# Will this change to a Trainium2 kernel pass its check?

The kernel runs 3 model parts in a row (loftr, wavlm, wan) on the 8 cores of one Trainium2 chip. It is written with Tile and Bass and kept as a source tree under src/, which a build step joins into one file. The check builds it, runs it in the instruction-level simulator with the race detector on, and compares the outputs with a reference. The source before the change passes.

## The change

~~~diff
--- a/src/common/fmnorm.py
+++ b/src/common/fmnorm.py
@@ -1,12 +1,13 @@
 from src.common.arena import Buf
 from src.common.kernel import ACT, ALU, BF16, F32, P
-def plan(name, kt, t, stage):
-    return [
+def plan(name, kt, t, stage, early=False):
+    out = [
         Buf(f"{name}_xb", (P, kt, t), BF16, stage, stage),
         Buf(f"{name}_c", (P, kt, t), F32, stage, stage),
         Buf(f"{name}_sq", (P, kt, t), BF16, stage, stage),
         Buf(f"{name}_r", (P, t), F32, stage, stage),
     ]
+    return out + ([Buf(f"{name}_g", (P, kt, t), F32, stage, stage)] if early else [])
 def feature_sum(k, src, what):
     kt, t = src.shape[1], src.shape[2]
     ps = k.banks.tile([P, t], F32, what)
@@ -22,6 +23,14 @@
     k.nc.scalar.activation(out=out, in_=out, func=ACT.Exp, scale=-0.5)
 def by_tile(h):
     return [h[:, i, :] for i in range(h.shape[1])]
+def by_half(h):
+    return [h[:, s, :] for s in halves(h.shape[1])]
+def folded_bias(k, weights, n, kt, shift, bias, out):
+    ps = k.spare.tile([P, n], F32, "folded")
+    for c in range(n):
+        for i in range(kt):
+            k.nc.tensor.matmul(ps[:, c : c + 1], weights(c, i), shift[:, i : i + 1], start=i == 0, stop=i == kt - 1)
+    k.nc.vector.tensor_tensor(out=out, in0=ps[:], in1=bias, op=ALU.add)
 def halves(kt):
     return slice(0, kt // 2), slice(kt // 2, kt)
 def layernorm(k, name, x, out, eps, gain=None, bias=None, xb=None, wide=None, fill=()):
@@ -39,10 +48,21 @@
         mean = across(total[:], kt // 2)
         nc.vector.scalar_tensor_tensor(out=c[:, s, :], in0=mean, scalar=-1.0 / n, in1=x[:, s, :], op0=ALU.mult, op1=ALU.add)
         nc.scalar.activation(out=sq[:, s, :], in_=c[:, s, :], func=ACT.Square)
+    if gain is not None and bias is None:
+        g = k.tile(f"{name}_g")
+        for s in halves(kt):
+            nc.vector.tensor_tensor(out=g[:, s, :], in0=c[:, s, :], in1=down(gain[:, s], t), op=ALU.mult)
     total = feature_sum(k, sq[:], "sqs")
     for work in fill[1:]:
         work()
     inv_root(k, r[:], total[:], n, eps)
+    if gain is not None and bias is None:
+        for s, half in zip(halves(kt), out):
+            nc.vector.tensor_tensor(out=half, in0=g[:, s, :], in1=across(r[:], kt // 2), op=ALU.mult)
+        if wide is not None:
+            nc.vector.tensor_tensor(out=c[:], in0=g[:], in1=across(r[:], kt), op=ALU.mult)
+            nc.vector.tensor_tensor(out=wide[0], in0=c[:], in1=down(wide[1], t), op=ALU.add)
+        return
     if gain is None:
         for s in halves(kt):
             nc.vector.tensor_tensor(out=out[:, s, :], in0=c[:, s, :], in1=across(r[:], kt // 2), op=ALU.mult)
@@ -51,6 +71,4 @@
         ci, one = c[:, i, :], slice(i, i + 1)
         nc.vector.scalar_tensor_tensor(out=ci, in0=ci, scalar=gain[:, one], in1=r[:], op0=ALU.mult, op1=ALU.mult)
         nc.scalar.activation(out=out[i], in_=ci, func=ACT.Identity, bias=bias[:, one])
-    if wide is not None:
-        nc.vector.tensor_tensor(out=wide[0], in0=c[:], in1=down(wide[1], t), op=ALU.add)
 
--- a/src/loftr/mlp.py
+++ b/src/loftr/mlp.py
@@ -5,11 +5,11 @@
 def up(k, cols):
     wup, pre, x1 = (k.tile(n) for n in ("l_wup", "l_pre", "l_x1"))
     hid, _ = tokenmlp.hidden(k, "l_hid", HIDDEN // P, OWN)
-    h = [k.tile(f"l_h2{i}")[:] for i in range(KT)]
+    h = [k.tile(f"l_h2{i}")[:, j, :] for i in (0, 1) for j in range(KT // 2)]
     k.nc.vector.tensor_tensor(out=x1[:], in0=x1[:], in1=down(cols["b_mdown"], OWN), op=ALU.add)
     weights = lambda n: [tokenmlp.cols(wup, i, n) for i in range(KT)]
-    steps = tokenmlp.gelu_steps(k, pre, hid, cols["b_mup"])
-    tokenmlp.project(k, "l_up", weights, h, HIDDEN // P, OWN, steps, [(pre, {0, 1}), *((t, {1}, g) for g, t in enumerate(hid)), (cols.cols, {0})])
+    steps = tokenmlp.gelu_steps(k, pre, hid, k.tile("l_bup"))
+    tokenmlp.project(k, "l_up", weights, h, HIDDEN // P, OWN, steps, [(pre, {0, 1}), *((t, {1}, g) for g, t in enumerate(hid)), (k.tile("l_bup"), {0})])
 def down_and_add(k):
     wdn, x1, y, every = (k.tile(n) for n in ("l_wdn", "l_x1", "l_y", "l_yall"))
     _, moving = tokenmlp.hidden(k, "l_hid", HIDDEN // P, OWN)
--- a/src/loftr/plan.py
+++ b/src/loftr/plan.py
@@ -26,7 +26,9 @@
         Buf("l_got", (WIDE, 8, OWN), BF16, "l.attn", "l.proj"),
         Buf("l_wo", (WIDE, 8, KT * P), BF16, "start", "l.proj"),
         Buf("l_x1", (P, KT, OWN), F32, "l.proj", "l.mlp"),
-        *(Buf(f"l_h2{i}", (P, OWN), BF16, "l.proj", "l.mlp") for i in range(KT)),
+        *(Buf(f"l_h2{i}", (P, KT // 2, OWN), BF16, "l.proj", "l.mlp") for i in (0, 1)),
+        Buf("l_shift", (P, KT), BF16, "l.proj", "l.proj"),
+        Buf("l_bup", (P, HIDDEN // P), F32, "l.proj", "l.mlp"),
         Buf("l_wup", (P, KT, HIDDEN), BF16, "start", "l.mlp"),
         Buf("l_wdn", (P, HIDDEN // P, KT * P), BF16, "l.proj", "l.mlp"),
         Buf("l_pre", (P, HIDDEN // P, OWN), F32, "l.mlp", "l.mlp"),
@@ -34,7 +36,7 @@
         Buf("l_y", (P, KT, HEAD), BF16, "l.mlp", "w.qkv"),
         Buf("l_yall", (P, KT, OWN), BF16, "l.mlp", "n.up"),
     ]
-    b += tokennorm.plan("l_ln", TILES, "l.norm") + attend.plan("l", TILES, D, "l.attn") + fmnorm.plan("l_ln2", KT, OWN, "l.proj")
+    b += tokennorm.plan("l_ln", TILES, "l.norm") + attend.plan("l", TILES, D, "l.attn") + fmnorm.plan("l_ln2", KT, OWN, "l.proj", early=True)
     b += collect.plan("l", OWN, KT, "n.up", "n.out")
     return b + vectors.plan("l", 64, "first", "l.norm", "l.mlp")
 def x_rows(i):
--- a/src/loftr/project.py
+++ b/src/loftr/project.py
@@ -1,10 +1,14 @@
 from src.common import fmnorm, tokenmlp
 from src.common.kernel import P
-from src.loftr.config import EPS, KT, OWN
+from src.loftr.config import EPS, HIDDEN, KT, OWN
+def fold(k, cols):
+    shift, w = k.tile("l_shift"), k.tile("l_wup")
+    k.nc.vector.tensor_copy(out=shift[:], in_=cols["b_m"])
+    fmnorm.folded_bias(k, lambda c, i: tokenmlp.cols(w, i, c), HIDDEN // P, KT, shift, cols["b_mup"], k.tile("l_bup")[:])
 def run(k, cols, fill=()):
     got, wo, x1 = k.tile("l_got"), k.tile("l_wo"), k.tile("l_x1")
     weights = lambda n: [wo[:, r, n * P : (n + 1) * P] for r in range(8)]
     moving = [got[:, r, :] for r in range(8)]
     tokenmlp.project(k, "l_o", weights, moving, KT, OWN, [tokenmlp.adding(k, x1, k.tile("l_res"))], [(x1, {0}), (k.tile("l_res"), {0})])
-    fmnorm.layernorm(k, "l_ln2", x1[:], [k.tile(f"l_h2{i}")[:] for i in range(KT)], EPS, cols["g_m"], cols["b_m"], fill=fill)
+    fmnorm.layernorm(k, "l_ln2", x1[:], [k.tile(f"l_h2{i}")[:] for i in (0, 1)], EPS, cols["g_m"], fill=fill)
 
--- a/src/schedule.py
+++ b/src/schedule.py
@@ -65,7 +65,8 @@
     headsplit.value_row(k, "w_bv", k.ins["wavlm_b_v"], w_plan.D)
     k.stream.at("l.proj", sent)
     l_norm.residual(k, cols)
-    warm(k, 12, flat(k.tile("l_send")))
+    l_project.fold(k, cols)
+    warm(k, 8)
     l_project.run(k, cols, fill=[lambda: warm(k, 5), lambda: warm(k, 8)])
     enter(k, "l.mlp")
     l_mlp.up(k, cols)
@@ -90,7 +91,8 @@
     enter(k, "w.proj", sent)
     n_modulation.silu(k, k.n_cols.turn())
     tables(k)
-    warm(k, 11, flat(k.tile("w_send")))
+    w_project.fold(k, cols)
+    warm(k, 9)
     sent = w_project.run(k, cols, fill=[lambda: warm(k, 5), lambda: warm(k, 8)])
     enter(k, "w.mlp", sent)
     n_memory.turn(k)
@@ -128,19 +130,20 @@
     barrier(k)
     n_project.run(k, cols)
     enter(k, "n.query", k.mark)
-    n_queries.run(k, cols, fill=lambda: warm(k, 3))
+    n_queries.run(k, cols)
     enter(k, "n.cross")
     n_cross.run(k)
     enter(k, "n.co")
     sent = n_output.run(k, cols, fill=[lambda: warm(k, 5), lambda: warm(k, 8)])
     enter(k, "n.up")
     k.index_on_scalar()
+    n_output.fold(k, cols)
     l_output.output(k)
     w_output.output(k)
     l_output.store_output(k, sent)
     w_output.store_output(k, sent)
     warm(k, 30)
-    splitmlp.up(k, n_mlp.SPLIT, cols["b_up"])
+    splitmlp.up(k, n_mlp.SPLIT, k.tile("n_bup")[:])
     n_mlp.last_residual(k)
     enter(k, "n.down")
     splitmlp.down(k, n_mlp.SPLIT)
--- a/src/wan/cross.py
+++ b/src/wan/cross.py
@@ -3,7 +3,7 @@
 from src.common.order import pulse, warm
 from src.wan.config import GROUP, HEADS, MEM, OWN
 def run(k):
-    nc, q, ck, cv = k.nc, k.tile("n_cq"), k.tile("n_ck"), k.tile("n_cv")
+    nc, q, ck, cv, root = k.nc, k.tile("n_cq"), k.tile("n_ck"), k.tile("n_cv"), k.tile("n_cqr")
     top, total, p, pt, mix = (k.tile(n) for n in ("n_cmax", "n_csum", "n_cp", "n_cpT", "n_cmix"))
     pairs = HEADS // 2
     for a in range(0, pairs, 2):
@@ -16,9 +16,10 @@
         pulse(k)
         pulse(k)
         nc.vector.reduce_max(out=top[:, a : a + 2], in_=ps[:], axis=AX.X, negate=True)
+        nc.vector.tensor_scalar(out=top[:, a : a + 2], in0=top[:, a : a + 2], scalar1=root[:], scalar2=None, op0=ALU.mult)
         for i in (0, 1):
             one = slice(a + i, a + i + 1)
-            nc.scalar.activation(out=p[:, a + i, :], in_=ps[:, i, :], func=ACT.Exp, bias=top[:, one], accum_out=total[:, one])
+            nc.scalar.activation(out=p[:, a + i, :], in_=ps[:, i, :], func=ACT.Exp, scale=root[:], bias=top[:, one], accum_out=total[:, one])
             nc.vector.reciprocal(out=total[:, one], in_=total[:, one])
             nc.vector.tensor_scalar(out=p[:, a + i, :], in0=p[:, a + i, :], scalar1=total[:, one], scalar2=None, op0=ALU.mult)
         ps = k.banks.tile([P, 2, 2, P], BF16, "cpT")
--- a/src/wan/output.py
+++ b/src/wan/output.py
@@ -5,11 +5,15 @@
 from src.wan.mlp import SPLIT
 from src.wan.modulation import GAIN2, derived, mod
 from src.wan.queries import from_blocks
+def fold(k, cols):
+    shift, w = k.tile("n_shift2"), k.tile("n_wup")
+    k.nc.vector.tensor_copy(out=shift[:], in_=mod(k, SHIFT2))
+    fmnorm.folded_bias(k, lambda c, i: tokenmlp.cols(w, i, c), SPLIT.tiles, KT, shift, cols["b_up"], k.tile("n_bup")[:])
 def run(k, cols, fill=()):
     mix, x1, x2 = k.tile("n_cmix"), k.tile("n_x1"), k.tile("n_x2")
     k.nc.gpsimd.tensor_tensor(out=x1[:], in0=x1[:], in1=down(cols["b_co"], OWN), op=ALU.add)
     moving = [mix[:, i, :] for i in range(KT)]
     tokenmlp.project(k, "n_co", from_blocks(k, "n_wco"), moving, KT, OWN, [tokenmlp.adding(k, x2, x1)], [(x2, {0}), (x1, {0})])
-    fmnorm.layernorm(k, "n_ln2", x2[:], fmnorm.by_tile(k.tile("n_h")), EPS, derived(k, GAIN2), mod(k, SHIFT2), fill=fill)
+    fmnorm.layernorm(k, "n_ln2", x2[:], fmnorm.by_half(k.tile("n_h")), EPS, derived(k, GAIN2), fill=fill)
     return splitmlp.gather(k, SPLIT, k.tile("n_h"))
 
--- a/src/wan/plan.py
+++ b/src/wan/plan.py
@@ -82,7 +82,7 @@
         Buf("n_cqraw", (P, KT, OWN), F32, "n.proj", "n.cross"),
         Buf("n_cqsq", (P, KT, OWN), BF16, "n.proj", "n.cross"),
         Buf("n_cqgain", (P, KT), F32, "n.proj", "n.cross"),
-        Buf("n_cqr", (P, OWN), F32, "n.proj", "n.cross"),
+        Buf("n_cqr", (P, 1), F32, "n.proj", "n.cross"),
         Buf("n_cq", (P, KT, OWN), BF16, "n.proj", "n.cross"),
         Buf("n_cmax", (P, pairs), F32, "n.cross", "n.cross"),
         Buf("n_csum", (P, pairs), F32, "n.cross", "n.cross"),
@@ -91,11 +91,13 @@
         Buf("n_cmix", (P, KT, OWN), BF16, "n.cross", "n.co"),
         Buf("n_x2", (P, KT, OWN), F32, "n.co", "n.out"),
         Buf("n_h", (P, KT, OWN), BF16, "n.co", "n.up"),
+        Buf("n_shift2", (P, KT), BF16, "n.up", "n.up"),
+        Buf("n_bup", (P, SPLIT.tiles), F32, "n.up", "n.up"),
         Buf("n_y", (P, KT, OWN), BF16, "n.out", "n.out"),
         Buf("n_ysum", (P, KT, OWN), F32, "n.out", "n.out"),
     ] + shared()
 def shared():
-    norms = fmnorm.plan("n_ln1", HALF, OWN, "w.norm") + fmnorm.plan("n_ln2", KT, OWN, "n.co")
+    norms = fmnorm.plan("n_ln1", HALF, OWN, "w.norm") + fmnorm.plan("n_ln2", KT, OWN, "n.co", early=True)
     outputs = [b for j, n in enumerate(PARTS) for b in collect.plan(f"n{j}", OWN, n, "n.down", "n.out")]
     return norms + splitmlp.plan(SPLIT, "n.proj", "n.co", "n.up", "n.down", "n.out") + outputs
 def buffers():
--- a/src/wan/queries.py
+++ b/src/wan/queries.py
@@ -1,19 +1,19 @@
 from src.common import fmnorm, tokenmlp
-from src.common.fmnorm import across, down, feature_sum, inv_root
-from src.common.kernel import ALU
+from src.common.fmnorm import down, inv_root
+from src.common.kernel import ALU, F32, P
 from src.wan.config import BLOCKS, EPS, F, KT, OWN, SCALE
 def from_blocks(k, name):
     blocks, per = [k.tile(f"{name}{i}") for i in range(BLOCKS)], KT // BLOCKS
     return lambda n: [tokenmlp.cols(blocks[n // per], i, n % per) for i in range(KT)]
-def run(k, cols, fill):
-    raw, sq, r, q = (k.tile(n) for n in ("n_cqraw", "n_cqsq", "n_cqr", "n_cq"))
-    total = feature_sum(k, sq[:], "cq")
-    fill()
+def run(k, cols):
+    nc, raw, sq, r, q = k.nc, *(k.tile(n) for n in ("n_cqraw", "n_cqsq", "n_cqr", "n_cq"))
     gain = k.tile("n_cqgain")
-    k.nc.vector.tensor_scalar(out=gain[:], in0=cols["g_cqn"], scalar1=SCALE, scalar2=None, op0=ALU.mult)
+    nc.vector.tensor_scalar(out=gain[:], in0=cols["g_cqn"], scalar1=SCALE, scalar2=None, op0=ALU.mult)
     for s in fmnorm.halves(KT):
-        k.nc.vector.tensor_tensor(out=raw[:, s, :], in0=raw[:, s, :], in1=down(gain[:, s], OWN), op=ALU.mult)
-    inv_root(k, r[:], total[:], F, EPS)
-    for s in fmnorm.halves(KT):
-        k.nc.vector.tensor_tensor(out=q[:, s, :], in0=raw[:, s, :], in1=across(r[:], KT // 2), op=ALU.mult)
+        nc.vector.tensor_tensor(out=q[:, s, :], in0=raw[:, s, :], in1=down(gain[:, s], OWN), op=ALU.mult)
+    ps = k.spare.tile([P, 1], F32, "cq")
+    for odd in (0, 1):
+        for i in range(KT):
+            nc.tensor.matmul(ps[odd * OWN : (odd + 1) * OWN, :], sq[:, i, :], k.consts.ones[:, 0:1], start=i == 0, stop=i == KT - 1)
+    inv_root(k, r[:], ps[:], F, EPS)
 
--- a/src/wavlm/mlp.py
+++ b/src/wavlm/mlp.py
@@ -4,7 +4,7 @@
 from src.wavlm.config import EPS, SPLIT
 def run(k, cols, late):
     x2, x3 = k.tile("w_x2"), k.tile("w_x3")
-    splitmlp.up(k, SPLIT, cols["b_up"])
+    splitmlp.up(k, SPLIT, k.tile("w_bup")[:])
     tables(k)
     trigger = splitmlp.down(k, SPLIT, late)
     for _, span, ps in splitmlp.sums(k, SPLIT):
--- a/src/wavlm/plan.py
+++ b/src/wavlm/plan.py
@@ -24,6 +24,8 @@
         Buf("w_wo", (WIDE, 8, KT * P), BF16, "w.qkv", "w.proj"),
         Buf("w_res", (P, KT, OWN), F32, "w.qkv", "w.proj"),
         Buf("w_both", (P, KT), F32, "w.proj", "w.proj"),
+        Buf("w_shift", (P, KT), BF16, "w.proj", "w.proj"),
+        Buf("w_bup", (P, SPLIT.tiles), F32, "w.proj", "w.mlp"),
         Buf("w_x1", (P, KT, OWN), F32, "w.proj", "w.proj"),
         Buf("w_x2", (P, KT, OWN), F32, "w.proj", "w.mlp"),
         Buf("w_h", (P, KT, OWN), BF16, "w.proj", "w.mlp"),
@@ -31,7 +33,7 @@
         Buf("w_y", (P, KT, OWN), BF16, "w.norm", "n.up"),
     ]
     b += splitmlp.plan(SPLIT, "w.qkv", "w.proj", "w.mlp", "w.mlp", "w.mlp")
-    b += attend.plan("w", TILES, D, "w.attn") + softmax.plan("w", TILES, BLOCK, "w.attn") + fmnorm.plan("w_ln1", KT, OWN, "w.proj")
+    b += attend.plan("w", TILES, D, "w.attn") + softmax.plan("w", TILES, BLOCK, "w.attn") + fmnorm.plan("w_ln1", KT, OWN, "w.proj", early=True)
     b += fmnorm.plan("w_ln2", KT, OWN, "w.norm") + collect.plan("w", OWN, KT, "n.up", "n.out")
     return b + vectors.plan("w", 72, "l.proj", "w.qkv", "w.norm")
 def hankel(k, tile):
--- a/src/wavlm/project.py
+++ b/src/wavlm/project.py
@@ -2,6 +2,10 @@
 from src.common.fmnorm import down
 from src.common.kernel import ALU, P
 from src.wavlm.config import EPS, KT, OWN, SPLIT
+def fold(k, cols):
+    shift, w = k.tile("w_shift"), k.tile("w_wup")
+    k.nc.vector.tensor_copy(out=shift[:], in_=cols["b_a"])
+    fmnorm.folded_bias(k, lambda c, i: tokenmlp.cols(w, i, c), SPLIT.tiles, KT, shift, cols["b_up"], k.tile("w_bup")[:])
 def residual(k, cols):
     k.nc.vector.tensor_tensor(out=k.tile("w_res")[:], in0=k.tile("l_y")[:], in1=down(cols["b_o"], OWN), op=ALU.add)
 def run(k, cols, *others, fill=()):
@@ -10,6 +14,6 @@
     weights = lambda n: [wo[:, r, n * P : (n + 1) * P] for r in range(8)]
     moving = [got[:, r, :] for r in range(8)]
     tokenmlp.project(k, "w_o", weights, moving, KT, OWN, [tokenmlp.adding(k, x1, k.tile("w_res"))], [(x1, {0}), (k.tile("w_res"), {0})])
-    fmnorm.layernorm(k, "w_ln1", x1[:], fmnorm.by_tile(k.tile("w_h")), EPS, cols["g_a"], cols["b_a"], wide=(k.tile("w_x2")[:], both), fill=fill)
+    fmnorm.layernorm(k, "w_ln1", x1[:], fmnorm.by_half(k.tile("w_h")), EPS, cols["g_a"], wide=(k.tile("w_x2")[:], both), fill=fill)
     return splitmlp.gather(k, SPLIT, k.tile("w_h"), *others)
 
~~~

## Review

The change adds folded_bias on k.spare and new tiles in several stages. How does src/schedule.py order the stages?

~~~text
$ cat -n src/schedule.py | sed -n '1,80p'
1	from contextlib import ExitStack
2	from src.common import consts, headsplit, splitmlp
3	from src.common.arena import MAIN, SPARE, Arena, Banks
4	from src.common.exchange import Exchange
5	from src.common.kernel import Kernel
6	from src.common.order import barrier, enter, flat, pulse, tables, warm
7	from src.common.pipeline import Pipeline
8	from src.common.stream import Stream
9	from src.loftr import attention as l_attention
10	from src.loftr import mlp as l_mlp
11	from src.loftr import norm as l_norm
12	from src.loftr import output as l_output
13	from src.loftr import plan as l_plan
14	from src.loftr import project as l_project
15	from src.wan import attention as n_attention
16	from src.wan import cross as n_cross
17	from src.wan import entry as n_entry
18	from src.wan import memory as n_memory
19	from src.wan import mlp as n_mlp
20	from src.wan import modulation as n_modulation
21	from src.wan import output as n_output
22	from src.wan import plan as n_plan
23	from src.wan import project as n_project
24	from src.wan import queries as n_queries
25	from src.wan import rope as n_rope
26	from src.wan import weights as n_weights
27	from src.wavlm import attention as w_attention
28	from src.wavlm import mlp as w_mlp
29	from src.wavlm import output as w_output
30	from src.wavlm import plan as w_plan
31	from src.wavlm import project as w_project
32	STAGES = ["first", "start", "l.norm", "l.qkv", "l.attn", "l.proj", "l.mlp"]
33	STAGES += ["w.qkv", "w.attn", "w.proj", "w.mlp", "w.norm"]
34	STAGES += ["n.qkv", "n.rope", "n.attn", "n.proj", "n.query", "n.cross", "n.co", "n.up", "n.down", "n.out"]
35	def run(tc, ins, outs):
36	    with ExitStack() as stack:
37	        k = Kernel(tc, ins, outs)
38	        bufs = consts.plan("first", "n.out") + l_plan.buffers() + w_plan.buffers() + n_plan.buffers()
39	        k.arena = Arena(k, bufs, STAGES, stack)
40	        k.banks, k.spare = Banks(k.arena, MAIN, "main"), Banks(k.arena, SPARE, "spare")
41	        k.stream = Stream(k, l_plan.loads() + w_plan.loads() + n_plan.loads())
42	        k.exchange, k.pipeline = Exchange(k), Pipeline(k, len(MAIN))
43	        loftr(k)
44	        wavlm(k)
45	        wan(k)
46	        k.stream.check()
47	def loftr(k):
48	    k.consts = consts.Consts(k)
49	    k.stream.at("first")
50	    tables(k)
51	    k.consts.load(k)
52	    k.l_cols = cols = l_plan.columns(k)
53	    headsplit.value_row(k, "l_bv", k.ins["loftr_b_v"], l_plan.D)
54	    warm(k, 20)
55	    enter(k, "start")
56	    enter(k, "l.norm")
57	    l_norm.run(k, cols, lambda: [pulse(k) for _ in range(3)])
58	    enter(k, "l.qkv")
59	    l_attention.project(k, cols)
60	    k.arena.enter("l.attn")
61	    sent = l_attention.run(k)
62	    barrier(k)
63	    k.arena.enter("l.proj")
64	    k.w_cols = w_plan.columns(k)
65	    headsplit.value_row(k, "w_bv", k.ins["wavlm_b_v"], w_plan.D)
66	    k.stream.at("l.proj", sent)
67	    l_norm.residual(k, cols)
68	    warm(k, 12, flat(k.tile("l_send")))
69	    l_project.run(k, cols, fill=[lambda: warm(k, 5), lambda: warm(k, 8)])
70	    enter(k, "l.mlp")
71	    l_mlp.up(k, cols)
72	    warm(k, 6)
73	    l_mlp.down_and_add(k)
74	    k.sent = l_output.hand_over(k)
75	    tables(k)
76	def wavlm(k):
77	    barrier(k)
78	    k.arena.enter("w.qkv")
79	    cols = k.w_cols.turn()
80	    k.stream.at("w.qkv", k.sent)
~~~

How does src/common/arena.py place the SBUF tiles and rotate the PSUM banks?

~~~text
$ cat -n src/common/arena.py | sed -n '1,80p'
1	from dataclasses import dataclass
2	from concourse import bass, mybir
3	from src.common.kernel import BF16, F32
4	BANK_BYTES = 2048
5	MAIN, SPARE = range(0, 6), range(6, 8)
6	SBUF_BYTES = 204 * 1024
7	SIZES = {F32: 4, BF16: 2, mybir.dt.int32: 4}
8	@dataclass
9	class Buf:
10	    name: str
11	    shape: tuple
12	    dtype: object
13	    born: str
14	    dies: str
15	    offset: int = -1
16	    @property
17	    def bytes(self):
18	        n = SIZES[self.dtype]
19	        for d in self.shape[1:]:
20	            n *= d
21	        return (n + 31) // 32 * 32
22	def first_fit(bufs, at):
23	    done = []
24	    for b in bufs:
25	        rivals = [d for d in done if at[d.born] <= at[b.dies] and at[b.born] <= at[d.dies]]
26	        spots = [0] + sorted(d.offset + d.bytes for d in rivals)
27	        b.offset = next(s for s in spots if all(s + b.bytes <= d.offset or d.offset + d.bytes <= s for d in rivals))
28	        done.append(b)
29	    return max(b.offset + b.bytes for b in done)
30	def place(bufs, stages):
31	    at = {s: i for i, s in enumerate(stages)}
32	    assert all(at[b.born] <= at[b.dies] for b in bufs), [b for b in bufs if at[b.born] > at[b.dies]]
33	    area = lambda b: b.bytes * (at[b.dies] - at[b.born] + 1)
34	    keys = [lambda b: -b.bytes, lambda b: -area(b), lambda b: (-(b.bytes // 8192), at[b.born]), lambda b: (-(b.bytes // 8192), -at[b.dies])]
35	    orders = [sorted(bufs, key=key) for key in keys]
36	    best = min(range(len(orders)), key=lambda i: first_fit(orders[i], at))
37	    peak = first_fit(orders[best], at)
38	    assert peak <= SBUF_BYTES, f"the plan needs {peak} bytes"
39	    return peak
40	class Arena:
41	    def __init__(self, k, bufs, stages, stack):
42	        names = [b.name for b in bufs]
43	        assert len(set(names)) == len(names), [n for n in names if names.count(n) > 1]
44	        self.peak = place(bufs, stages)
45	        self.bufs, self.tiles, self.stages, self.now = {b.name: b for b in bufs}, {}, list(stages), 0
46	        self.pool = stack.enter_context(k.tc.tile_pool(name="arena", bufs=1))
47	        self.psum = stack.enter_context(k.tc.tile_pool(name="banks", bufs=1, space=bass.MemoryType.PSUM))
48	    def enter(self, stage):
49	        at = self.stages.index(stage)
50	        assert at >= self.now, f"{stage} comes ahead of {self.stages[self.now]}"
51	        self.now = at
52	    def tile(self, name):
53	        b = self.bufs[name]
54	        assert self.stages.index(b.born) <= self.now <= self.stages.index(b.dies), f"{self.stages[self.now]}: {b}"
55	        if name not in self.tiles:
56	            self.tiles[name] = self.pool.tile(list(b.shape), b.dtype, name=name, tag=name, offset=b.offset)
57	        return self.tiles[name]
58	class Banks:
59	    def __init__(self, arena, banks, label):
60	        self.arena, self.banks, self.label, self.n = arena, list(banks), label, 0
61	    def tile(self, shape, dtype=F32, what="ps"):
62	        bank = self.banks[self.n % len(self.banks)]
63	        self.n += 1
64	        name = f"{self.label}_{what}_{self.n}"
65	        return self.arena.psum.tile(list(shape), dtype, name=name, tag=name, offset=bank * BANK_BYTES)
~~~

Those lines showed that the placement is first fit by stage life and that the spare tiles rotate over two banks at fixed offsets. What do the current bodies of feature_sum, inv_root and layernorm in src/common/fmnorm.py do?

~~~text
$ cat -n src/common/fmnorm.py | sed -n '1,60p'
1	from src.common.arena import Buf
2	from src.common.kernel import ACT, ALU, BF16, F32, P
3	def plan(name, kt, t, stage):
4	    return [
5	        Buf(f"{name}_xb", (P, kt, t), BF16, stage, stage),
6	        Buf(f"{name}_c", (P, kt, t), F32, stage, stage),
7	        Buf(f"{name}_sq", (P, kt, t), BF16, stage, stage),
8	        Buf(f"{name}_r", (P, t), F32, stage, stage),
9	    ]
10	def feature_sum(k, src, what):
11	    kt, t = src.shape[1], src.shape[2]
12	    ps = k.banks.tile([P, t], F32, what)
13	    for i in range(kt):
14	        k.nc.tensor.matmul(ps[:], k.consts.ones, src[:, i, :], start=i == 0, stop=i == kt - 1)
15	    return ps
16	def across(row, kt):
17	    return row.unsqueeze(1).to_broadcast([row.shape[0], kt, row.shape[1]])
18	def down(cols, t):
19	    return cols.unsqueeze(2).to_broadcast([cols.shape[0], cols.shape[1], t])
20	def inv_root(k, out, total, n, eps):
21	    k.nc.scalar.activation(out=out, in_=total, func=ACT.Ln, scale=1.0 / n, bias=k.consts.scalar[eps])
22	    k.nc.scalar.activation(out=out, in_=out, func=ACT.Exp, scale=-0.5)
23	def by_tile(h):
24	    return [h[:, i, :] for i in range(h.shape[1])]
25	def halves(kt):
26	    return slice(0, kt // 2), slice(kt // 2, kt)
27	def layernorm(k, name, x, out, eps, gain=None, bias=None, xb=None, wide=None, fill=()):
28	    nc, (kt, t) = k.nc, x.shape[1:]
29	    n = kt * P
30	    c, sq, r = (k.tile(f"{name}_{s}") for s in ("c", "sq", "r"))
31	    if xb is None:
32	        xb = k.tile(f"{name}_xb")[:]
33	        for s in halves(kt):
34	            nc.scalar.copy(out=xb[:, s, :], in_=x[:, s, :])
35	    total = feature_sum(k, xb, "sum")
36	    for work in fill[:1]:
37	        work()
38	    for s in halves(kt):
39	        mean = across(total[:], kt // 2)
40	        nc.vector.scalar_tensor_tensor(out=c[:, s, :], in0=mean, scalar=-1.0 / n, in1=x[:, s, :], op0=ALU.mult, op1=ALU.add)
41	        nc.scalar.activation(out=sq[:, s, :], in_=c[:, s, :], func=ACT.Square)
42	    total = feature_sum(k, sq[:], "sqs")
43	    for work in fill[1:]:
44	        work()
45	    inv_root(k, r[:], total[:], n, eps)
46	    if gain is None:
47	        for s in halves(kt):
48	            nc.vector.tensor_tensor(out=out[:, s, :], in0=c[:, s, :], in1=across(r[:], kt // 2), op=ALU.mult)
49	        return
50	    for i in range(kt):
51	        ci, one = c[:, i, :], slice(i, i + 1)
52	        nc.vector.scalar_tensor_tensor(out=ci, in0=ci, scalar=gain[:, one], in1=r[:], op0=ALU.mult, op1=ALU.mult)
53	        nc.scalar.activation(out=out[i], in_=ci, func=ACT.Identity, bias=bias[:, one])
54	    if wide is not None:
55	        nc.vector.tensor_tensor(out=wide[0], in0=c[:], in1=down(wide[1], t), op=ALU.add)
~~~

The next matter is the life of n_wup and w_wup: what stages does src/common/splitmlp.py give them, and who reads them?

~~~text
$ cat -n src/common/splitmlp.py | sed -n '1,80p'
1	from dataclasses import dataclass
2	from src.common.arena import Buf
3	from src.common.exchange import gathering, scattering
4	from src.common.kernel import ACT, BF16, CORES, F32, P
5	from src.common.pipeline import Group
6	@dataclass
7	class Split:
8	    name: str
9	    kt: int
10	    tiles: int
11	    own: int
12	    sends: int
13	    parts: tuple
14	    @property
15	    def per(self):
16	        return self.kt // self.sends
17	    def cuts(self):
18	        return [(j, sum(self.parts[:j]), n) for j, n in enumerate(self.parts)]
19	def plan(s, loads, gather, up, down, sums):
20	    t = CORES * s.own
21	    out = [
22	        *(Buf(f"{s.name}_hT{i}", (P, CORES, s.per, s.own), BF16, gather, up) for i in range(s.sends)),
23	        Buf(f"{s.name}_wup", (P, s.kt, s.tiles * P), BF16, loads, up),
24	        Buf(f"{s.name}_wdn", (P, s.tiles, s.kt * P), BF16, loads, down),
25	    ]
26	    out += [Buf(f"{s.name}_hid{i}", (P, t), BF16, up, down) for i in range(s.tiles)]
27	    for kind in ("part", "got"):
28	        out += [Buf(f"{s.name}_{kind}{j}", (P, CORES, n, s.own), BF16, down, sums) for j, _, n in s.cuts()]
29	    return out
30	def gather(k, s, h, *others):
31	    every = [k.tile(f"{s.name}_hT{i}")[:] for i in range(s.sends)]
32	    pieces = [gathering(every[i], h[:, i * s.per : (i + 1) * s.per, :], "R p k c -> S p R k c") for i in range(s.sends)]
33	    return k.exchange.together(*pieces, *others)
34	def up(k, s, bias):
35	    h, w = [k.tile(f"{s.name}_hT{i}") for i in range(s.sends)], k.tile(f"{s.name}_wup")
36	    banks = [k.banks.tile([P, CORES, s.own], F32, "up") for _ in range(s.tiles)]
37	    one = lambda i, t: (banks[t][:], w[:, i, t * P : (t + 1) * P], h[i // s.per][:, :, i % s.per, :])
38	    hid = [k.tile(f"{s.name}_hid{t}") for t in range(s.tiles)]
39	    def gelu(t):
40	        ps = banks[t][:].rearrange("p r c -> p (r c)")
41	        return "scalar", [lambda: k.nc.scalar.activation(out=hid[t][:], in_=ps, func=ACT.Gelu_apprx_tanh, bias=bias[:, t : t + 1])]
42	    tail = s.kt // 3
43	    order = [(i, t) for i in range(s.kt - tail) for t in range(s.tiles)]
44	    order += [(i, t) for t in range(s.tiles) for i in range(s.kt - tail, s.kt)]
45	    uses = [(tile, {0}, t) for t, tile in enumerate(hid)] + [(bias.tensor, {0})]
46	    groups = [Group(banks[t], [one(i, t) for i in range(s.kt)]) for t in range(s.tiles)]
47	    k.pipeline.run(f"{s.name}_up", groups, [gelu], uses, [(t, i) for i, t in order])
48	def down(k, s, late=None):
49	    w, hid = k.tile(f"{s.name}_wdn"), [k.tile(f"{s.name}_hid{t}") for t in range(s.tiles)]
50	    with k.exchange.round([k.tile(f"{s.name}_got{j}")[:] for j, _, _ in s.cuts()] + ([late[0]] if late else [])) as r:
51	        for j, a, m in s.cuts():
52	            part, got = k.tile(f"{s.name}_part{j}"), k.tile(f"{s.name}_got{j}")
53	            banks = [k.banks.tile([P, CORES, s.own], F32, "down") for _ in range(m)]
54	            flat = lambda c: banks[c][:].rearrange("p s c -> p (s c)")
55	            operands = lambda c: [(flat(c), w[:, i, (a + c) * P : (a + c + 1) * P], hid[i][:]) for i in range(s.tiles)]
56	            groups = [Group(banks[c], operands(c)) for c in range(m)]
57	            k.pipeline.run(f"{s.name}_down{j}", groups, [narrowing(k, part, banks)], [(part, {0})])
58	            r.send(scattering(got[:], part[:], "R p S n c -> S p R n c"))
59	        trigger = r.cc.last_trigger
60	        if late:
61	            r.send(late[1]())
62	    return trigger
63	def narrowing(k, part, banks):
64	    def step(c):
65	        engine = "scalar" if c % 2 else "vector"
66	        copy = k.nc.scalar.copy if c % 2 else k.nc.vector.tensor_copy
67	        return engine, [lambda: copy(out=part[:, :, c, :], in_=banks[c][:])]
68	    return step
69	def sums(k, s):
70	    for j, a, n in s.cuts():
71	        got, ps = k.tile(f"{s.name}_got{j}"), k.banks.tile([P, n, s.own], F32, "sum")
72	        for r in range(CORES):
73	            k.nc.tensor.matmul(ps[:], k.consts.eye, got[:, r], start=r == 0, stop=r == CORES - 1)
74	        yield j, slice(a, a + n), ps
~~~

The lives of the weights depend on the stage names passed in. The later lines of src/wan/plan.py hold the shared tiles and the loads. In which stage is n_wup loaded?

~~~text
$ cat -n src/wan/plan.py | sed -n '81,150p'
81	        *(Buf(f"n_x1b{j}", (P, m, OWN), BF16, "n.proj", "n.proj") for j, (_, m) in enumerate(chunks(KT, tokenmlp.per_bank(OWN)))),
82	        Buf("n_cqraw", (P, KT, OWN), F32, "n.proj", "n.cross"),
83	        Buf("n_cqsq", (P, KT, OWN), BF16, "n.proj", "n.cross"),
84	        Buf("n_cqgain", (P, KT), F32, "n.proj", "n.cross"),
85	        Buf("n_cqr", (P, OWN), F32, "n.proj", "n.cross"),
86	        Buf("n_cq", (P, KT, OWN), BF16, "n.proj", "n.cross"),
87	        Buf("n_cmax", (P, pairs), F32, "n.cross", "n.cross"),
88	        Buf("n_csum", (P, pairs), F32, "n.cross", "n.cross"),
89	        Buf("n_cp", (P, pairs, MEM), BF16, "n.cross", "n.cross"),
90	        Buf("n_cpT", (P, pairs, 2, P), BF16, "n.cross", "n.cross"),
91	        Buf("n_cmix", (P, KT, OWN), BF16, "n.cross", "n.co"),
92	        Buf("n_x2", (P, KT, OWN), F32, "n.co", "n.out"),
93	        Buf("n_h", (P, KT, OWN), BF16, "n.co", "n.up"),
94	        Buf("n_y", (P, KT, OWN), BF16, "n.out", "n.out"),
95	        Buf("n_ysum", (P, KT, OWN), F32, "n.out", "n.out"),
96	    ] + shared()
97	def shared():
98	    norms = fmnorm.plan("n_ln1", HALF, OWN, "w.norm") + fmnorm.plan("n_ln2", KT, OWN, "n.co")
99	    outputs = [b for j, n in enumerate(PARTS) for b in collect.plan(f"n{j}", OWN, n, "n.down", "n.out")]
100	    return norms + splitmlp.plan(SPLIT, "n.proj", "n.co", "n.up", "n.down", "n.out") + outputs
101	def buffers():
102	    return early() + attention() + tail() + vectors.plan("n", 104, "w.qkv", "w.proj", "n.out")
103	def mod_slice(k, group):
104	    n = MODS[group] * P
105	    return bass.ds(k.pid * n + (2 * F if group else 0), n)
106	def mod_columns(k, tile, group):
107	    return [(tile[:], k.ins["wan_w_mod"][:, mod_slice(k, group)].rearrange("(kt p) c -> p kt c", p=P))]
108	def loads():
109	    def rows(name):
110	        return lambda k, t: [(t[:], k.ins[name].rearrange("(kt p) c -> p kt c", p=P))]
111	    def block(name, i):
112	        n = F // BLOCKS
113	        return lambda k, t: [(t[:], k.ins[name].rearrange("(kt p) c -> p kt c", p=P)[:, :, i * n : (i + 1) * n])]
114	    def head_columns(i):
115	        return lambda k, t: headsplit.head_rows(t[:], k.ins["wan_w_o"][:, i * F // 2 : (i + 1) * F // 2], D)
116	    def trig(k, t):
117	        return [(t[:, i], k.ins[f"wan_{c}"].rearrange("(n p) c -> p n c", p=P)) for i, c in enumerate(("cos", "sin"))]
118	    def up_columns(k, t):
119	        k.nc.vector.memset(t[:, :, UP:], 0.0)
120	        return [(t[:, :, 0:UP], k.ins["wan_w_up"].rearrange("(kt p) c -> p kt c", p=P))]
121	    def down_rows(k, t):
122	        k.nc.vector.memset(t[:, len(UP_TILES) - 1, :], 0.0)
123	        return [(t[0:n, i, :], k.ins["wan_w_down"][a : a + n, :]) for i, (a, n) in enumerate(UP_TILES)]
124	    def half_of_rows(i):
125	        n = HALF * P
126	        return lambda k, t: headsplit.weight_pieces(k, t, D, *(k.ins[f"wan_w_{c}"][i * n : (i + 1) * n, :] for c in "qkv"))
127	    return [
128	        Load("n_mem", lambda k, t: [(t[:], k.ins["wan_mem"][:, :])]),
129	        Load("n_wck", rows("wan_w_ck")),
130	        Load("n_wmod0", lambda k, t: mod_columns(k, t, 0)),
131	        Load("n_wraw0", half_of_rows(0)),
132	        Load("n_wraw1", half_of_rows(1)),
133	        Load("n_wcv", rows("wan_w_cv")),
134	        Load("n_trig", trig),
135	        Load("n_wmod1", lambda k, t: mod_columns(k, t, 1)),
136	        *(Load(f"n_woA{i}", head_columns(i)) for i in (0, 1)),
137	        Load("n_woB", lambda k, t: headsplit.shared_rows(t[:], k.ins["wan_w_o"], D)),
138	        *(Load(f"n_wcq{i}", block("wan_w_cq", i)) for i in range(BLOCKS)),
139	        *(Load(f"n_wco{i}", block("wan_w_co", i)) for i in range(BLOCKS)),
140	        Load("n_wup", up_columns),
141	        Load("n_wdn", down_rows),
142	    ]
143	def columns(k):
144	    i = k.ins
145	    parts = [("cond", whole(i["wan_cond"].rearrange("o f -> (o f)")))]
146	    parts += [(c, whole(i[f"wan_{c}"])) for c in ("b_o", "b_cq", "g_cqn", "b_co", "b_down", "b_up", "b_ck", "g_ckn")]
147	    parts += [(f"b_mod{g}", [(0, MODS[g] * P, i["wan_b_mod"][mod_slice(k, g)])]) for g in (0, 1)]
148	    parts += [(c, headsplit.columns(k, i[f"wan_{c}"], D, "q")) for c in ("b_q", "b_k", "g_qn", "g_kn")]
149	    return vectors.Columns(k, "n", parts)
~~~

n_wup is born in n.proj, ahead of the fold in n.up. Hazards: the n_wup read, bank reuse, new tiles beside others, and the pipeline waits on bias tiles. Who else reads the h tiles, the bias columns and the SHIFT2 columns?

~~~text
$ grep -rnE 'l_h2|w_h\b|"n_h"|n_cqr|n_cqraw|n_cq\b|b_mup|b_up|b_m"|b_a"|SHIFT2|GAIN2|w_both|l_wup|w_wup|n_wup|_bup' src
src/main.py:13:    spec |= {"wan_w_up": (None, ALL), "wan_b_up": (ALL,)}
src/main.py:15:    spec |= {"wavlm_w_up": (None, ALL), "wavlm_b_up": (ALL,), "wavlm_w_down": (ALL, None), "wavlm_pos_bias": (PAIR, None)}
src/wan/queries.py:9:    raw, sq, r, q = (k.tile(n) for n in ("n_cqraw", "n_cqsq", "n_cqr", "n_cq"))
src/wan/cross.py:6:    nc, q, ck, cv = k.nc, k.tile("n_cq"), k.tile("n_ck"), k.tile("n_cv")
src/wan/config.py:13:SHIFT1, SCALE1, GATE1, SHIFT2, SCALE2, GATE2 = range(6)
src/wan/output.py:4:from src.wan.config import EPS, KT, OWN, SHIFT2
src/wan/output.py:6:from src.wan.modulation import GAIN2, derived, mod
src/wan/output.py:13:    fmnorm.layernorm(k, "n_ln2", x2[:], fmnorm.by_tile(k.tile("n_h")), EPS, derived(k, GAIN2), mod(k, SHIFT2), fill=fill)
src/wan/output.py:14:    return splitmlp.gather(k, SPLIT, k.tile("n_h"))
src/wan/project.py:16:    res, gated, x1, raw, sq = (k.tile(n) for n in ("n_res", "n_gated", "n_x1", "n_cqraw", "n_cqsq"))
src/wan/plan.py:82:        Buf("n_cqraw", (P, KT, OWN), F32, "n.proj", "n.cross"),
src/wan/plan.py:85:        Buf("n_cqr", (P, OWN), F32, "n.proj", "n.cross"),
src/wan/plan.py:86:        Buf("n_cq", (P, KT, OWN), BF16, "n.proj", "n.cross"),
src/wan/plan.py:93:        Buf("n_h", (P, KT, OWN), BF16, "n.co", "n.up"),
src/wan/plan.py:140:        Load("n_wup", up_columns),
src/wan/plan.py:146:    parts += [(c, whole(i[f"wan_{c}"])) for c in ("b_o", "b_cq", "g_cqn", "b_co", "b_down", "b_up", "b_ck", "g_ckn")]
src/wan/modulation.py:18:GAIN1, GAIN2, BIAS1, BIAS2 = range(4)
src/wan/modulation.py:25:    k.nc.vector.tensor_scalar(out=derived(k, GAIN2), in0=mod(k, SCALE2), scalar1=1.0, scalar2=None, op0=ALU.add)
src/wavlm/mlp.py:7:    splitmlp.up(k, SPLIT, cols["b_up"])
src/wavlm/mlp.py:14:    fmnorm.layernorm(k, "w_ln2", k.tile("w_x3")[:], fmnorm.by_tile(k.tile("w_y")), EPS, cols["g_m"], cols["b_m"], fill=fill)
src/wavlm/project.py:8:    got, wo, x1, both = k.tile("w_got"), k.tile("w_wo"), k.tile("w_x1"), k.tile("w_both")[:]
src/wavlm/project.py:9:    k.nc.vector.tensor_tensor(out=both, in0=cols["b_a"], in1=cols["b_down"], op=ALU.add)
src/wavlm/project.py:13:    fmnorm.layernorm(k, "w_ln1", x1[:], fmnorm.by_tile(k.tile("w_h")), EPS, cols["g_a"], cols["b_a"], wide=(k.tile("w_x2")[:], both), fill=fill)
src/wavlm/project.py:14:    return splitmlp.gather(k, SPLIT, k.tile("w_h"), *others)
src/wavlm/plan.py:26:        Buf("w_both", (P, KT), F32, "w.proj", "w.proj"),
src/wavlm/plan.py:29:        Buf("w_h", (P, KT, OWN), BF16, "w.proj", "w.mlp"),
src/wavlm/plan.py:52:    return out + [Load("w_wup", rows("wavlm_w_up")), Load("w_wdn", rows("wavlm_w_down"))]
src/wavlm/plan.py:55:    parts = [(c, whole(i[f"wavlm_{c}"])) for c in ("b_o", "g_a", "b_a", "b_up", "b_down", "g_m", "b_m")]
src/schedule.py:98:    warm(k, 8, flat(k.tile("w_h"), 384))
src/schedule.py:143:    splitmlp.up(k, n_mlp.SPLIT, cols["b_up"])
src/loftr/norm.py:27:    g, b = cols["g_a"], cols["b_a"]
src/loftr/mlp.py:6:    wup, pre, x1 = (k.tile(n) for n in ("l_wup", "l_pre", "l_x1"))
src/loftr/mlp.py:8:    h = [k.tile(f"l_h2{i}")[:] for i in range(KT)]
src/loftr/mlp.py:11:    steps = tokenmlp.gelu_steps(k, pre, hid, cols["b_mup"])
src/loftr/project.py:9:    fmnorm.layernorm(k, "l_ln2", x1[:], [k.tile(f"l_h2{i}")[:] for i in range(KT)], EPS, cols["g_m"], cols["b_m"], fill=fill)
src/loftr/plan.py:29:        *(Buf(f"l_h2{i}", (P, OWN), BF16, "l.proj", "l.mlp") for i in range(KT)),
src/loftr/plan.py:30:        Buf("l_wup", (P, KT, HIDDEN), BF16, "start", "l.mlp"),
src/loftr/plan.py:50:        Load("l_wup", rows("loftr_w_mup")),
src/loftr/plan.py:55:    parts = [(c, whole(i[f"loftr_{c}"])) for c in ("g_a", "b_a", "b_o", "g_m", "b_m", "b_mup", "b_mdown")]
~~~

How does src/common/pipeline.py wait for operands, bias tiles and PSUM banks inside its sections?

~~~text
$ cat -n src/common/pipeline.py | sed -n '1,80p'
1	from collections import Counter
2	from dataclasses import dataclass
3	@dataclass
4	class Group:
5	    ps: object
6	    matmuls: list
7	    shared: bool = False
8	class Pipeline:
9	    def __init__(self, k, depth):
10	        self.k, self.depth, self.sems = k, depth, {}
11	    def sem(self, *key):
12	        if key not in self.sems:
13	            self.sems[key] = self.k.tc.alloc_semaphore("pipe_" + "_".join(map(str, key)))
14	        return self.sems[key]
15	    def run(self, name, groups, steps, uses, order=None, frees=0, needs=None):
16	        nc, counts, at = self.k.nc, Counter(), []
17	        for g in range(len(groups)):
18	            row = []
19	            for s, step in enumerate(steps):
20	                if (work := step(g)) is None:
21	                    continue
22	                engine, makers = work
23	                counts[s, engine] += 1
24	                row.append((engine, self.sem(s, engine), counts[s, engine], makers))
25	            at.append(row)
26	        matmuls = [m for group in groups for m in group.matmuls]
27	        done = {(self.sem("pe"), len(groups)): whole(ap for m in matmuls for ap in m[1:])}
28	        for (s, engine), n in counts.items():
29	            banks = [g.ps[:] for g in groups] if s == frees else []
30	            done[self.sem(s, engine), n] = banks + [u[0][:] for u in uses if s in u[1] and len(u) == 2]
31	        for tile, of, g in (u for u in uses if len(u) == 3):
32	            for s in of:
33	                done.setdefault(at[g][s][1:3], []).append(tile[:])
34	        with self.k.tc.tile_critical(name=name, done=done) as self.k.mark:
35	            self._fill(groups, order, [row[frees][1:3] for row in at], {m: at[g][s][1:3] for m, (g, s) in (needs or {}).items()})
36	            for beat in range(len(groups) + len(steps) - 1):
37	                for s, g in ((s, beat - s) for s in reversed(range(len(steps))) if 0 <= beat - s < len(groups) and s < len(at[beat - s])):
38	                    engine, sem, _, makers = at[g][s]
39	                    before = (self.sem("pe"), g + 1) if s == 0 else at[g][s - 1][1:3]
40	                    getattr(nc, engine).wait_ge(*before)
41	                    for make in makers[:-1]:
42	                        make()
43	                    makers[-1]().then_inc(sem, 1)
44	    def _fill(self, groups, order, free, needs):
45	        assert order is None or len(groups) <= self.depth
46	        for g, i in order or [(g, i) for g, group in enumerate(groups) for i in range(len(group.matmuls))]:
47	            if i == 0 and g >= self.depth:
48	                self.k.nc.tensor.wait_ge(*free[g - self.depth])
49	            if (g, i) in needs:
50	                self.k.nc.tensor.wait_ge(*needs[g, i])
51	            (out, lhsT, rhs), end = groups[g].matmuls[i], i == len(groups[g].matmuls) - 1
52	            one = self.k.nc.tensor.matmul(out, lhsT, rhs, start=i == 0, stop=end, skip_group_check=groups[g].shared)
53	            if end:
54	                one.then_inc(self.sem("pe"), 1)
55	def whole(aps):
56	    return [tensor[:] for tensor in {ap.tensor.name: ap.tensor for ap in aps}.values()]
~~~

The pipeline is driven by src/common/tokenmlp.py as the change itself shows. What do project, cols, gelu_steps and adding in that file take and index?

~~~text
$ cat -n src/common/tokenmlp.py | sed -n '1,60p'
1	from src.common.arena import Buf
2	from src.common.fmnorm import down
3	from src.common.kernel import ACT, ALU, BF16, F32, P
4	from src.common.matmul import chunks
5	from src.common.pipeline import Group
6	def project(k, name, weights, moving, n_tiles, t, steps, uses):
7	    groups = project_groups(k, weights, moving, n_tiles, t)
8	    spans = [a for a, _ in chunks(n_tiles, per_bank(t))]
9	    wrap = lambda step: lambda g: step(spans[g], groups[g].ps)
10	    k.pipeline.run(name, groups, [wrap(step) for step in steps], uses)
11	def project_groups(k, weights, moving, n_tiles, t):
12	    groups = []
13	    for a, m in chunks(n_tiles, per_bank(t)):
14	        ps = k.banks.tile([P, m, t], F32, "proj")
15	        columns = [list(weights(a + i)) for i in range(m)]
16	        matmuls = [(ps[:, i, :], columns[i][j], moving[j]) for j in range(len(moving)) for i in range(m)]
17	        groups.append(Group(ps, matmuls, shared=True))
18	    return groups
19	def adding(k, out, res):
20	    def step(a, ps):
21	        m = ps.shape[1]
22	        def half(s):
23	            to = slice(a + s.start, a + s.stop)
24	            return lambda: k.nc.vector.tensor_tensor(out=out[:, to, :], in0=ps[:, s, :], in1=res[:, to, :], op=ALU.add)
25	        return "vector", [half(slice(0, m // 2)), half(slice(m // 2, m))]
26	    return step
27	def per_bank(t):
28	    return 512 // t
29	def hidden_plan(name, tiles, t, born, dies):
30	    return [Buf(f"{name}{i}", (P, m, t), BF16, born, dies) for i, (_, m) in enumerate(chunks(tiles, per_bank(t)))]
31	def hidden(k, name, tiles, t):
32	    banks = [k.tile(f"{name}{i}") for i in range(len(chunks(tiles, per_bank(t))))]
33	    return banks, [banks[i // per_bank(t)][:, i % per_bank(t), :] for i in range(tiles)]
34	def gelu_steps(k, pre, hid, bias):
35	    def add(a, ps):
36	        m, t = ps.shape[1], ps.shape[2]
37	        span = slice(a, a + m)
38	        return "vector", [lambda: k.nc.vector.tensor_tensor(out=pre[:, span, :], in0=ps[:], in1=down(bias[:, span], t), op=ALU.add)]
39	    def gelu(a, ps):
40	        span, out = slice(a, a + ps.shape[1]), hid[a // per_bank(ps.shape[2])]
41	        return "scalar", [lambda: k.nc.scalar.activation(out=out[:], in_=pre[:, span, :], func=ACT.Gelu_apprx_tanh)]
42	    return [add, gelu]
43	def cols(w, kt, n):
44	    return w[:, kt, n * P : (n + 1) * P]
~~~

The change rewrites the row scaling inside the cross attention. What shape and partition layout do the score tile, the maximum and the queries have in src/wan/cross.py?

~~~text
$ cat -n src/wan/cross.py | sed -n '1,45p'
1	from src.common.kernel import ACT, ALU, AX, BF16, F32, P
2	from src.common.matmul import transpose
3	from src.common.order import pulse, warm
4	from src.wan.config import GROUP, HEADS, MEM, OWN
5	def run(k):
6	    nc, q, ck, cv = k.nc, k.tile("n_cq"), k.tile("n_ck"), k.tile("n_cv")
7	    top, total, p, pt, mix = (k.tile(n) for n in ("n_cmax", "n_csum", "n_cp", "n_cpT", "n_cmix"))
8	    pairs = HEADS // 2
9	    for a in range(0, pairs, 2):
10	        ps = k.banks.tile([P, 2, MEM], F32, "cs")
11	        for i in (0, 1):
12	            for odd in (0, 1):
13	                j, h = divmod(2 * (a + i) + odd, GROUP)
14	                out = ps[odd * OWN : (odd + 1) * OWN, i, :].rearrange("p (b c) -> p b c", b=2)
15	                nc.tensor.matmul(out, q[:, j * GROUP + h, :], ck[:, 2 * j : 2 * j + 2, h, :], start=True, stop=True)
16	        pulse(k)
17	        pulse(k)
18	        nc.vector.reduce_max(out=top[:, a : a + 2], in_=ps[:], axis=AX.X, negate=True)
19	        for i in (0, 1):
20	            one = slice(a + i, a + i + 1)
21	            nc.scalar.activation(out=p[:, a + i, :], in_=ps[:, i, :], func=ACT.Exp, bias=top[:, one], accum_out=total[:, one])
22	            nc.vector.reciprocal(out=total[:, one], in_=total[:, one])
23	            nc.vector.tensor_scalar(out=p[:, a + i, :], in0=p[:, a + i, :], scalar1=total[:, one], scalar2=None, op0=ALU.mult)
24	        ps = k.banks.tile([P, 2, 2, P], BF16, "cpT")
25	        for i in (0, 1):
26	            for half in (0, 1):
27	                transpose(k, ps[:, i, half, :], p[:, a + i, half * P : (half + 1) * P])
28	        nc.scalar.copy(out=pt[:, a : a + 2], in_=ps[:])
29	    warm(k, 4)
30	    for a in range(0, HEADS, 6):
31	        ps = k.banks.tile([P, 6, OWN], F32, "cmix")
32	        for i in range(6):
33	            pair, odd = divmod(a + i, 2)
34	            j, h = divmod(a + i, GROUP)
35	            for half in (0, 1):
36	                v = cv[:, 2 * j + half, h * P : (h + 1) * P]
37	                nc.tensor.matmul(ps[:, i, :], v, pt[:, pair, half, odd * OWN : (odd + 1) * OWN], start=half == 0, stop=half == 1)
38	        nc.vector.tensor_copy(out=mix[:, a : a + 6, :], in_=ps[:])
~~~

The fold in n.up copies mod(k, SHIFT2). What do mod, derived and make in src/wan/modulation.py return?

~~~text
$ cat -n src/wan/modulation.py | sed -n '1,60p'
1	from src.common.exchange import gathering
2	from src.common.kernel import ACT, ALU, F32, P
3	from src.wan.config import GATE1, GATE2, KT, MODS, SCALE1, SCALE2, SHIFT1
4	def silu(k, cols):
5	    k.nc.scalar.activation(out=k.tile("n_silu")[:], in_=cols["cond"], func=ACT.Silu)
6	def make(k, cols, group):
7	    w, s, own = k.tile(f"n_wmod{group}"), k.tile("n_silu"), k.tile(f"n_modown{group}")
8	    n = MODS[group]
9	    ps = k.spare.tile([P, n], F32, "mod")
10	    for c in range(n):
11	        for i in range(KT):
12	            k.nc.tensor.matmul(ps[:, c : c + 1], w[:, i, c * P : (c + 1) * P], s[:, i : i + 1], start=i == 0, stop=i == KT - 1)
13	    k.nc.vector.tensor_tensor(out=own[:], in0=ps[:], in1=cols[f"b_mod{group}"], op=ALU.add)
14	    return gathering(k.tile(f"n_mod{group}")[:], own[:], "R p c -> S p R c")
15	def mod(k, which):
16	    group, at = (0, which) if which < 2 else (1, which - 2)
17	    return k.tile(f"n_mod{group}")[:].rearrange("p r c -> p (r c)")[:, at * KT : (at + 1) * KT]
18	GAIN1, GAIN2, BIAS1, BIAS2 = range(4)
19	def derived(k, which):
20	    return k.tile(f"n_modx{which}")[:]
21	def derive_first(k):
22	    k.nc.vector.tensor_scalar(out=derived(k, GAIN1), in0=mod(k, SCALE1), scalar1=1.0, scalar2=None, op0=ALU.add)
23	    k.nc.vector.tensor_copy(out=k.tile("n_shift")[:], in_=mod(k, SHIFT1))
24	def derive_others(k, cols):
25	    k.nc.vector.tensor_scalar(out=derived(k, GAIN2), in0=mod(k, SCALE2), scalar1=1.0, scalar2=None, op0=ALU.add)
26	    for which, gate, bias in ((BIAS1, GATE1, "b_o"), (BIAS2, GATE2, "b_down")):
27	        k.nc.vector.tensor_tensor(out=derived(k, which), in0=mod(k, gate), in1=cols[bias], op=ALU.mult)
~~~

The results showed that the pipeline section lists its bias tile through uses, and that the tile order of the h list agrees with moving. What does an item of Columns in src/common/vectors.py return, in particular for b_up?

~~~text
$ cat -n src/common/vectors.py | sed -n '1,60p'
1	from src.common.arena import Buf
2	from src.common.kernel import BF16, F32, P
3	def plan(layer, rows, first, used, last):
4	    return [Buf(f"{layer}_rows", (P, P), BF16, first, used), Buf(f"{layer}_cols", (P, rows), F32, used, last)]
5	class Columns:
6	    def __init__(self, k, layer, parts, queue="sync"):
7	        self.k, self.layer, self.spans = k, layer, {}
8	        rows, self.cols = k.tile(f"{layer}_rows"), None
9	        k.nc.gpsimd.memset(rows[:], 0.0)
10	        top, loads = 0, []
11	        for key, pieces in parts:
12	            end = 0
13	            for at, n, src in pieces:
14	                row, end = top + at // P, max(end, at + n)
15	                full = n // P if at % P == 0 else 0
16	                if full:
17	                    loads.append((rows[row : row + full, :], src[0 : full * P].rearrange("(n p) -> n p", p=P)))
18	                if n % P:
19	                    tail = src[full * P : n] if full else src
20	                    loads.append((rows[row + full : row + full + 1, at % P : at % P + n % P], tail.rearrange("(o p) -> o p", o=1)))
21	            self.spans[key] = (top, top + (end + P - 1) // P)
22	            top = self.spans[key][1]
23	        self.top = top
24	        k.stream.small(f"{layer}_rows", loads, queue)
25	    def turn(self):
26	        k, ps, self.cols = self.k, self.k.spare.tile([P, P], BF16, f"{self.layer}_cols"), self.k.tile(f"{self.layer}_cols")
27	        k.nc.tensor.transpose(ps[:, 0:P], k.tile(f"{self.layer}_rows")[:], k.consts.eye)
28	        k.nc.vector.tensor_copy(out=self.cols[:, 0 : self.top], in_=ps[:, 0 : self.top])
29	        return self
30	    def __getitem__(self, key):
31	        a, b = self.spans[key]
32	        return self.cols[:, a:b]
33	def whole(src):
34	    return [(0, src.shape[0], src)]
~~~

Those lines showed that an item of Columns is an access pattern of its layer's {layer}_cols tile, n_cols for wan. The query norm now writes one PSUM column on partitions 0 to 63 and 64 to 127, and src/wan/cross.py passes a column as the scale of an activation. What do the docs say of start flags, of output partitions and of scale as a column?

~~~text
$ grep -rnE 'start=True|zero region|accumulation group|skip_group_check|scale.*(AP|per.partition|column)|negate|base partition|accum_out' docs
(library or docs, not printed)
~~~

The docs gave start flags per quadrant, so partitions 0 to 63 and 64 to 127 do not disturb each other, and a column is allowed as scale.

## Verdict

1. The change moves the shifts of three norms into folded up biases, multiplies by the gain before the root, and scales cross scores after the matmul.
2. Early weight reads: l_wup, w_wup and n_wup are loaded in start, w.qkv and n.proj, before their folds.
3. PSUM: folded and cq are read directly after their matmuls; Banks.tile rotates. Groups open one after another, as in modulation.make; partitions 0-63 and 64-127 share no quadrant.
4. Sections: l_bup stands in uses, and splitmlp.up lists bias.tensor; moving tensors come through whole().
5. SBUF: n.proj gains no tile; the exact first-fit peak was not computed and stays open, likely harmless.
6. Values weigh most. Rows odd * OWN + token match between root and cs; the negated maximum times the positive root fits Exp with scale root. Columns c and tiles i match tokenmlp.cols. The padded n_wup columns are zero, n_rows is cleared, and w_both already holds b_a. The h tiles feed the up projections, besides one warm-up on w_h.
7. The likely outcome is a pass.

Forecast: passes.

## The check

~~~text
tile_stack_loftr_wavlm_wan.py: 46 modules, 1789 lines
Relative error of output 0 in the simulator: 2.912e-03
Relative error of output 1 in the simulator: 8.213e-03
Relative error of output 2 in the simulator: 7.885e-03
1 passed
~~~

## What the pass rests on

The check passed with relative errors of 2.912e-03, 8.213e-03 and 7.885e-03, so the answer held. The folds put every column of a bias into one spare bank, with one group per column. Does the safety rest on each column's group being closed before the next group starts in that bank?

In folded_bias of src/common/fmnorm.py the loop over c encloses the loop over i, so the group of column c reaches stop before column c + 1 starts in the same bank. A start clears the written bits of the whole bank on the quadrants it touches. With i outside, the groups of all columns would be open together: the second start would meet the open group of the first column. The simulator's group check should stop the run there; were it skipped, partial sums would be overwritten.

~~~diff
--- a/src/common/fmnorm.py
+++ b/src/common/fmnorm.py
@@ -27,8 +27,8 @@
     return [h[:, s, :] for s in halves(h.shape[1])]
 def folded_bias(k, weights, n, kt, shift, bias, out):
     ps = k.spare.tile([P, n], F32, "folded")
-    for c in range(n):
-        for i in range(kt):
+    for i in range(kt):
+        for c in range(n):
             k.nc.tensor.matmul(ps[:, c : c + 1], weights(c, i), shift[:, i : i + 1], start=i == 0, stop=i == kt - 1)
     k.nc.vector.tensor_tensor(out=out, in0=ps[:], in1=bias, op=ALU.add)
 def halves(kt):
~~~

The build likely succeeds and the run stops in l.proj at the second matmul of the folded tile, with a message of the group check about a start while a group is open in that bank.

~~~text
tile_stack_loftr_wavlm_wan.py: 46 modules, 1789 lines
E   concourse.bass_interp.WorkerFailure: Worker process crashed during simulation: 1 (exit code 1), 2 (exit code 1), 3 (exit code 1), 4 (exit code 1), 5 (exit code 1), 6 (exit code 1), 7 (exit code 1), 8 (exit code 1)
E   Worker 1 raised RuntimeError: I-653: start=True matmul into spare_folded_49_651 clears the has_written bits of its PSUM bank on partitions 0-127 while an accumulation group is still open there (no stop=True yet): that group's next start=False matmul would overwrite its partial sums instead of accumulating
E   caused by RuntimeError: in instruction I-653: OpDebugInfo(OpDebugInfoData { op_name: None, tensorizer_id: None, filename: Some("tile_stack_loftr_wavlm_wan.py"), lineno: Some(602), bass_funcname: Some("common_fmnorm__folded_bias"), kernel_name: Some("test_tile_stack_loftr_wavlm_wan:timed_kernel"), 
E   (The other workers' errors are in this exception's `raised`, and on stderr.)
1 failed
~~~

## Why

In folded_bias of src/common/fmnorm.py, the loop over columns encloses the loop over i, so each column's accumulation group in the spare tile "folded" reaches stop before the next column's group starts. The changed kernel passed with relative errors of 2.912e-03, 8.213e-03 and 7.885e-03. With only these two loops exchanged, worker 1 raised a RuntimeError: a start=True matmul into spare_folded_49_651 met an accumulation group still open in its bank. The runs do not isolate the weight loads, the bias tiles listed in uses, the SBUF placement or the query root on two partition halves.

Column groups that each began with start=True and closed one after another in a shared PSUM bank held here, as in make of src/wan/modulation.py before and after the change, while the interleaved column groups of folded_bias, each with its own start=True, failed.

Read before the verdict: src/schedule.py:1-80, src/common/arena.py:1-80, src/common/fmnorm.py:1-60, src/common/splitmlp.py:1-80, src/wan/plan.py:81-150, src/common/pipeline.py:1-80, src/common/tokenmlp.py:1-60, src/wan/cross.py:1-45, src/wan/modulation.py:1-60, src/common/vectors.py:1-60.
